# Will this change to a Trainium2 kernel pass its check?

The kernel runs 3 model parts in a row (internvit, dcn, santa) on the 8 cores of one Trainium2 chip. It is written with Tile and Bass and kept as a source tree under src/, which a build step joins into one file. The check builds it, runs it in the instruction-level simulator with the race detector on, and compares the outputs with a reference. The source before the change passes.

## The change

~~~diff
--- a/src/dcn/flow.py
+++ b/src/dcn/flow.py
@@ -10,10 +10,10 @@
     env.exchange.scatter(sb["dcn_hid1r"][:], sb["dcn_hid1"][:])
 def branches(env):
     ring, norm = env.banks.ring("dcn"), Norm(env, env.banks.ring("dcn_small"))
-    env.stream.enter("dcn_cross1", depth=8, behind="third left", upto="sa_wdown_1")
+    env.stream.enter("dcn_cross1", depth=8, behind="third left")
     rest.cross1(env, ring, norm)
     rest.deep2(env, ring, norm)
-    env.stream.enter("dcn_deep2", depth=8, after=["dcn_hid2s"], upto="sa_wdown_3")
+    env.stream.enter("dcn_deep2", depth=8, after=["dcn_hid2s"], upto="sa_wdown_4")
     norm.inverse()
     return ring, norm
 def last(env, ring, norm):
@@ -21,5 +21,5 @@
     y0 = results.FirstHalfOfY0(env)
     y0.turn()
     y0.copy(0)
-    return y0, rest.deep3(env, ring, {3: [lambda: results.turn_second_half_of_y0(env)]})
+    return y0, rest.deep3(env, ring, {3: [lambda: results.rows_of_y0s_second_half(env)]})
 
--- a/src/internvit/back.py
+++ b/src/internvit/back.py
@@ -28,7 +28,6 @@
     finish.total(env, 0, env.banks.ring("iv_small"))
     env.exchange.gather(env.sb["dcn_xT"][:], env.sb["iv_yT0"][:], "R p c t -> S p R c t")
     mlp.down(env, 1, banks)
-    send_part(env, 1)
     warm.keep(env, banks[2], 2, env.sb["iv_hid1_0"][:])
 def finish_second(env):
     finish.total(env, 1, env.banks.ring("y0_1"))
--- a/src/internvit/plan.py
+++ b/src/internvit/plan.py
@@ -60,8 +60,8 @@
     out += halves("iv_h2all", [128, 8, 8, 64], BF16, ("iv_values", "iv_proj1"), up)
     for m in range(4):
         out += [Buf(f"iv_hid{b}_{m}", [128, 512], BF16, up[b], down[b]) for b in (0, 1)]
-    out += halves("iv_part", [128, 8, 8, 64], BF16, down, ("iv_up1", "dcn_cross1"))
-    out += halves("iv_recv", [128, 8, 512], BF16, ("iv_proj1", "iv_up1"), finish)
+    out += halves("iv_part", [128, 8, 8, 64], BF16, down, ("iv_up1", "dcn_deep2"))
+    out += halves("iv_recv", [128, 8, 512], BF16, ("iv_proj1", "dcn_cross1"), finish)
     out += [Buf("iv_yT0", [128, 8, 64], BF16, "iv_finish0", "dcn_cross1"), Buf("iv_yT1", [128, 8, 64], BF16, "iv_finish1", "dcn_deep3")]
     return out
 
--- a/src/results.py
+++ b/src/results.py
@@ -33,11 +33,12 @@
         env.nc.gpsimd.memset(env.sb[yT][:, :, PAIR:], 0.0)
 def turn_y1(env):
     copy_twice(env, Y1, Y1.turn(env, env.banks.ring("y1"), env.sb["dcn_y1"]), env.nc.scalar.copy)
-def turn_second_half_of_y0(env):
+def rows_of_y0s_second_half(env):
     copy_twice(env, Y0[1], Y0[1].turn(env, env.banks.ring("y0_1"), [env.sb["iv_yT1"]]), env.nc.scalar.copy)
-def send_second_half_of_y0(env):
+    send(env, Y0[1])
+def send_y1(env):
     env.nc.gpsimd.keepalive_nop([env.nc.gpsimd.lower_ap(env.sb["sa_hall"][:])])
-    send(env, Y0[1])
+    send(env, Y1)
 def send(env, rows):
     env.exchange.send_to_zero(rows.slots(env), rows.whole(env), rows.mine(env))
 def store_y1(env):
--- a/src/santa/flow.py
+++ b/src/santa/flow.py
@@ -25,12 +25,13 @@
     results.turn_y1(env)
     y0.turn()
     y0.copy(3)
-    results.send_second_half_of_y0(env)
     y0.store([(results.Y0[1], env.outs[0], CUTS[1])], ["sa_hall"])
     results.clear_y2(env)
-def perceptron(env):
+    return statistics
+def perceptron(env, statistics):
     sb, banks = env.sb, env.banks.ids("sa_up")
-    results.send(env, results.Y1)
+    statistics.send()
+    results.send_y1(env)
     warm.keep(env, env.banks.ids("sa_warm")[0], 2, sb["sa_wup_0"][:, 0, 0:512])
     spread = norm.Spread(env)
     spread.combine()
--- a/src/santa/norm.py
+++ b/src/santa/norm.py
@@ -29,7 +29,8 @@
             self.nc.tensor.matmul(out, self.weights, self.sb["sa_sq"][:, m, :], start=m == 0, stop=m == HALF - 1)
         for i, ps in enumerate((self.means, self.squares)):
             self.nc.scalar.copy(stats[:, i, :], ps[0:1].rearrange("p s t -> p (s t)"))
-        self.env.exchange.gather(self.sb["sa_statsr"][:], stats[:], "R p k t -> S p R k t")
+    def send(self):
+        self.env.exchange.gather(self.sb["sa_statsr"][:], self.sb["sa_stats"][:], "R p k t -> S p R k t")
 class Spread:
     def __init__(self, env):
         self.env, self.nc, self.sb = env, env.nc, env.sb
--- a/src/santa/plan.py
+++ b/src/santa/plan.py
@@ -16,7 +16,7 @@
         Buf("sa_c", [128, 8, 48], BF16, "sa_norm", "sa_norm"),
         Buf("sa_sq", [128, 8, 48], BF16, "sa_norm", "sa_norm"),
         Buf("sa_stats", [1, 2, 48], F32, "sa_norm", "sa_finish"),
-        Buf("sa_statsr", [1, 8, 2, 48], F32, "dcn_cross1", "sa_up"),
+        Buf("sa_statsr", [1, 8, 2, 48], F32, "sa_norm", "sa_up"),
         Buf("sa_scratch", [1, 2, 4, 48], F32, "sa_up", "sa_up"),
         Buf("sa_rows", [1, 2, 4, 48], F32, "sa_up", "sa_up"),
         Buf("sa_rows_parts", [1, 2, 2, 4, 48], BF16, "sa_up", "sa_up"),
--- a/src/schedule.py
+++ b/src/schedule.py
@@ -57,14 +57,15 @@
         front.attention(env, units, steps, folds)
     with meet([sb[n][:] for n in ("iv_h2all1", "iv_recv0")], 2, "second"):
         back.first_half(env)
-    with meet([sb[n][:] for n in ("dcn_xT", "iv_recv1", "dcn_hid1r", "dcn_x1r")], 4, "third"):
+    with meet([sb[n][:] for n in ("dcn_xT", "dcn_x1r", "dcn_hid1r")], 3, "third"):
         back.second_half(env)
         dcn_flow.columns(env)
     env.order.mark("third left", env.exchange.left)
-    with meet([sb[n][:] for n in ("dcn_statsr", "dcn_hid2s", "sa_hall", "sa_statsr", results.Y0[1].name)], 6, "fourth"):
+    with meet([sb[n][:] for n in ("iv_recv1", "dcn_statsr", "dcn_hid2s", results.Y0[1].name, "sa_hall")], 6, "fourth"):
+        back.send_part(env, 1)
         ring, norm = dcn_flow.branches(env)
         back.finish_second(env)
-        sa_flow.tokens(env, norm, *dcn_flow.last(env, ring, norm))
-    with meet([sb[n][:] for n in (results.Y1.name, "sa_recv0", "sa_recv1", results.Y2[0].name)], 5, "fifth"):
-        sa_flow.perceptron(env)
+        statistics = sa_flow.tokens(env, norm, *dcn_flow.last(env, ring, norm))
+    with meet([sb[n][:] for n in ("sa_statsr", results.Y1.name, "sa_recv0", "sa_recv1", results.Y2[0].name)], 6, "fifth"):
+        sa_flow.perceptron(env, statistics)
 
~~~

## Review

The diff moves sends between the meets of src/schedule.py and changes their counts, for example iv_recv1 leaves the third meet and joins the fourth. This look asks how meet is defined in src/schedule.py and what surrounds the changed hunk.

~~~text
$ cat -n src/schedule.py | sed -n '1,75p'
1	from contextlib import ExitStack
2	from src import results
3	from src.common import consts, vectors
4	from src.common.arena import Arena
5	from src.common.banks import Banks
6	from src.common.env import Env
7	from src.common.kinds import ENG, PSUM
8	from src.common.tables import LN_EXP
9	from src.dcn import config as dcn_config
10	from src.dcn import first as dcn_first
11	from src.dcn import flow as dcn_flow
12	from src.dcn import plan as dcn_plan
13	from src.dcn import weights as dcn_weights
14	from src.internvit import back, front, qkv
15	from src.internvit import config as iv_config
16	from src.internvit import plan as iv_plan
17	from src.internvit import weights as iv_weights
18	from src.santa import config as sa_config
19	from src.santa import flow as sa_flow
20	from src.santa import plan as sa_plan
21	from src.santa import weights as sa_weights
22	STAGES = ["load", "iv_norm", "iv_values", "iv_attend0", "iv_proj0", "iv_proj1", "iv_up0", "iv_down0"]
23	STAGES += ["iv_up1", "iv_finish0", "iv_down1", "dcn_first", "dcn_cross1", "dcn_deep2", "iv_finish1", "dcn_deep3", "dcn_join"]
24	STAGES += ["sa_norm", "sa_up", "sa_down", "sa_finish"]
25	def run(tc, ins, outs):
26	    with ExitStack() as stack:
27	        pool = stack.enter_context(tc.tile_pool(name="arena", bufs=1))
28	        psum = stack.enter_context(tc.tile_pool(name="banks", bufs=1, space=PSUM))
29	        weights = iv_weights.weights(ins) + dcn_weights.weights(ins) + sa_weights.weights(ins)
30	        bufs = consts.buffers(STAGES[0], STAGES[-1]) + vectors.buffers(STAGES[0], STAGES[-1])
31	        bufs += iv_plan.buffers() + dcn_plan.buffers() + sa_plan.buffers() + results.buffers()
32	        bufs += [b for w in weights for b in w.buffers()]
33	        env = Env(tc, ins, outs, Arena(pool, STAGES, bufs), Banks(psum, iv_plan.BANKS, dcn_plan.BANKS, sa_plan.BANKS))
34	        env.stream.add(iv_weights.first_loads(ins), weights)
35	        stack.enter_context(tc.manual_schedule(engines={ENG.PE, ENG.Activation, ENG.DVE, ENG.Pool, ENG.SP}))
36	        setup(env)
37	        layers(env)
38	def setup(env):
39	    env.tables.use(LN_EXP)
40	    env.rank.on(env.nc.scalar)
41	    env.stream.enter("load", depth=8, upto="dcn_wd2_7")
42	    iv_weights.early_vectors(env)
43	    qkv.prepare(env)
44	    for page, prefix, names in (
45	        (0, "internvit", iv_config.VECTORS),
46	        (0, "dcn", dcn_config.VECTORS),
47	        (1, "dcn", dcn_config.MORE_VECTORS),
48	        (1, "santa", sa_config.VECTORS),
49	    ):
50	        for v in names:
51	            env.vectors.load(page, f"{prefix}_{v}", env.ins[f"{prefix}_{v}"][:], env.nc.gpsimd)
52	def layers(env):
53	    sb, meet = env.sb, env.exchange.open
54	    units, steps = front.keys_and_values(env)
55	    with meet([sb[n][:] for n in ("iv_mixr0", "iv_mixr1", "iv_h2all0")], 3, "first"):
56	        folds = [lambda: dcn_first.fold(env, "dcn_wd1"), lambda: dcn_first.fold(env, "dcn_wc0"), lambda: dcn_first.bias_plus_one(env)]
57	        front.attention(env, units, steps, folds)
58	    with meet([sb[n][:] for n in ("iv_h2all1", "iv_recv0")], 2, "second"):
59	        back.first_half(env)
60	    with meet([sb[n][:] for n in ("dcn_xT", "iv_recv1", "dcn_hid1r", "dcn_x1r")], 4, "third"):
61	        back.second_half(env)
62	        dcn_flow.columns(env)
63	    env.order.mark("third left", env.exchange.left)
64	    with meet([sb[n][:] for n in ("dcn_statsr", "dcn_hid2s", "sa_hall", "sa_statsr", results.Y0[1].name)], 6, "fourth"):
65	        ring, norm = dcn_flow.branches(env)
66	        back.finish_second(env)
67	        sa_flow.tokens(env, norm, *dcn_flow.last(env, ring, norm))
68	    with meet([sb[n][:] for n in (results.Y1.name, "sa_recv0", "sa_recv1", results.Y2[0].name)], 5, "fifth"):
69	        sa_flow.perceptron(env)
~~~

Line 53 shows that meet is env.exchange.open, and lines 22-24 give the stage order that plans lifetimes. The import list names src.common modules, so this look follows env.exchange: how does open use the buffer list and the count?

~~~text
$ cat -n src/common/exchange.py | sed -n '1,80p'
1	from contextlib import contextmanager
2	from src.common.rank import CORES, GROUP
3	from src.common.routes import Route, arms
4	class Exchange:
5	    def __init__(self, tc):
6	        self.tc, self.cc, self.left = tc, None, None
7	    @contextmanager
8	    def open(self, landing, transfers, stream):
9	        with self.tc.collective(replica_groups=GROUP, shared_outs=landing, sems=transfers + 1, stream=stream) as self.cc:
10	            self.used, self.sources, self.counted = 0, [], 0
11	            yield
12	            assert self.used == transfers, (self.used, transfers)
13	            if len(self.sources) > self.counted:
14	                self.leave()
15	    def leave(self):
16	        new, self.counted = self.sources[self.counted :], len(self.sources)
17	        inc = len(new) * self.tc.nc.gpsimd.remote_dma_broadcast_local_sem_inc
18	        self.left = self.cc.wait_inc(self.cc.sems[0], inc, acquire_for_writing=new, block_collective=True)
19	    def next_sem(self):
20	        self.used += 1
21	        return self.cc.sems[self.used]
22	    def _broadcast(self, out, mine, **form):
23	        sem = self.next_sem()
24	        inc = self.cc.remote_dma_broadcast_einops(out, mine, remote_sem=sem, local_sem=self.cc.sems[0], **form)
25	        self.sources.append(mine)
26	        self.cc.wait_inc(sem, inc, acquire=[out])
27	    def gather(self, out, mine, pattern="R p f -> S p R f"):
28	        self._broadcast(out, mine, repeat=pattern)
29	    def scatter(self, out, mine, pattern="R p S f -> S p R f"):
30	        self._broadcast(out, mine, rearrange=pattern)
31	    def swap(self, landing, mine, slots=False, ahead=None):
32	        sem, local = self.next_sem(), self.next_sem() if ahead is True else None
33	        for arm, rank in arms(self.tc):
34	            to, out = Route(arm, rank ^ 1), landing[:, rank % 2, :] if slots else landing
35	            self.cc.remote_dma(out, mine, remote_sem=sem, local_sem=local, pid=to.pid, routing_id=to.routing_id, dma_engine_mask=to.engines)
36	            self.cc.wait_inc(sem, Route(arm, rank, rank ^ 1).engines.bit_count(), acquire=[landing])
37	            if ahead not in (None, True):
38	                left, source = ahead
39	                self.cc.wait_inc(left, to.engines.bit_count(), acquire_for_writing=[source], block_collective=True)
40	        return local, mine
41	    def send_to_zero(self, slots, whole, mine):
42	        sem = self.next_sem()
43	        for arm, rank in arms(self.tc):
44	            to = Route(arm, 0)
45	            if rank:
46	                self.cc.remote_dma(slots[rank], mine, remote_sem=sem, pid=to.pid, routing_id=to.routing_id, dma_engine_mask=to.engines)
47	            else:
48	                arrivals = sum(Route(arm, 0, sender).engines.bit_count() for sender in range(1, CORES))
49	                self.cc.wait_inc(sem, arrivals, acquire=[whole])
~~~

The listing shows sems[0] beside the counted semaphores, an assertion on how many of these were taken, and a leave wait on sems[0] counting broadcasts only (line 25); swap with ahead=True takes two semaphores (line 32), and send_to_zero has no local semaphore. This look asks where the transfers, leave, marks and stream entries named in the diff stand in src/.

~~~text
$ grep -rnE 'exchange\.|\.leave\(|\.mark\(|stream\.|send_part|Spread|Statistics|statistics|sa_stats|results\.|cc\b' src
src/internvit/proj.py:21:        pairs = [(env.stream.chunk("iv_wo", r)[:, m * 128 : (m + 1) * 128], env.sb[f"iv_mixr{half}"][:, r, :]) for r in range(8)]
src/internvit/mlp.py:14:            lhsT = self.env.stream.chunk("iv_wup", c)[:, m * 128 : (m + 1) * 128]
src/internvit/mlp.py:22:        pairs = [(env.stream.chunk("iv_wup", c)[:, m * 128 : (m + 1) * 128], h2[:, :, c, :]) for c in range(CHUNKS)]
src/internvit/mlp.py:31:        pairs = [(env.stream.chunk("iv_wdown", k)[:, n * 128 : (n + 1) * 128], hid[k]) for k in range(4)]
src/internvit/front.py:16:        self.env.exchange.gather(sb[f"iv_h2all{half}"][:], sb[f"iv_h2{half}"][:], "R p c t -> S p R c t")
src/internvit/front.py:65:    env.exchange.scatter(sb[f"iv_mixr{half}"][:], sb["iv_mixT"][:, half])
src/internvit/front.py:67:        env.stream.enter("iv_attend0", depth=8, after=["iv_mixr0"], upto="dcn_wd3_7")
src/internvit/front.py:69:        env.stream.enter("iv_up0", depth=8, after=["iv_h2all0", "iv_mixr1"], upto="sa_wup_7")
src/internvit/fold.py:9:        accumulate(nc, ps[:, m : m + 1], [(env.stream.chunk("iv_wup", c)[:, m * 128 : (m + 1) * 128], sb["iv_bm"][:, c : c + 1]) for c in range(CHUNKS)])
src/internvit/scores.py:17:        self.scores, self.acc, self.rows = {}, {}, {}
src/internvit/scores.py:46:            self.acc[u] = self.mixed.next([128, 512])
src/internvit/scores.py:48:        self.nc.tensor.matmul(self.acc[u][:], lhsT, self.sb[f"iv_pt{tick % 4}"][:], start=t == 0, stop=t == 7)
src/internvit/scores.py:51:        acc, inv = self.acc.pop(u), self.sb["iv_inv"]
src/internvit/scores.py:53:        softmax.inverse(self.env, inv[mine, 0, :], acc[sums, :], inv[mine, 1, :])
src/internvit/scores.py:56:            self.nc.vector.tensor_mul(out, pick(acc[mine, :], half, first, n, row), pick(inv[mine, 0, :], half, first, n, row))
src/internvit/back.py:5:def send_part(env, half):
src/internvit/back.py:6:    env.exchange.scatter(env.sb[f"iv_recv{half}"][:], env.sb[f"iv_part{half}"][:].rearrange("p s n t -> p s (n t)"))
src/internvit/back.py:23:    send_part(env, 0)
src/internvit/back.py:29:    env.exchange.gather(env.sb["dcn_xT"][:], env.sb["iv_yT0"][:], "R p c t -> S p R c t")
src/internvit/back.py:31:    send_part(env, 1)
src/schedule.py:31:        bufs += iv_plan.buffers() + dcn_plan.buffers() + sa_plan.buffers() + results.buffers()
src/schedule.py:34:        env.stream.add(iv_weights.first_loads(ins), weights)
src/schedule.py:41:    env.stream.enter("load", depth=8, upto="dcn_wd2_7")
src/schedule.py:53:    sb, meet = env.sb, env.exchange.open
src/schedule.py:63:    env.order.mark("third left", env.exchange.left)
src/schedule.py:64:    with meet([sb[n][:] for n in ("dcn_statsr", "dcn_hid2s", "sa_hall", "sa_statsr", results.Y0[1].name)], 6, "fourth"):
src/schedule.py:68:    with meet([sb[n][:] for n in (results.Y1.name, "sa_recv0", "sa_recv1", results.Y2[0].name)], 5, "fifth"):
src/dcn/first.py:23:    first = accumulate(nc, ps[:], [(env.stream.chunk(weight, c)[:, m * 128 : (m + 1) * 128], sb["dcn_xT"][:, :, c, :]) for c in range(8)])
src/dcn/first.py:25:        env.order.mark(weight, first)
src/dcn/norm.py:37:    def statistics(self):
src/dcn/norm.py:48:        return self.env.exchange.swap(sb["dcn_statsr"][:], stats[:], ahead=True)
src/dcn/flow.py:8:    env.exchange.scatter(sb["dcn_x1r"][:], sb["dcn_x1"][:])
src/dcn/flow.py:10:    env.exchange.scatter(sb["dcn_hid1r"][:], sb["dcn_hid1"][:])
src/dcn/flow.py:13:    env.stream.enter("dcn_cross1", depth=8, behind="third left", upto="sa_wdown_1")
src/dcn/flow.py:16:    env.stream.enter("dcn_deep2", depth=8, after=["dcn_hid2s"], upto="sa_wdown_3")
src/dcn/flow.py:21:    y0 = results.FirstHalfOfY0(env)
src/dcn/flow.py:24:    return y0, rest.deep3(env, ring, {3: [lambda: results.turn_second_half_of_y0(env)]})
src/dcn/rest.py:7:    pairs = [(env.stream.chunk(weight, c)[:, cols], part) for c, part in enumerate(x)]
src/dcn/rest.py:32:            ahead = norm.statistics()
src/dcn/rest.py:37:    env.exchange.swap(env.sb["dcn_hid2s"][:], hid2, slots=True, ahead=ahead)
(77 lines in all)
~~~

The exchange lines do not say how a tile is placed or freed. Line 33 of src/schedule.py builds Arena from STAGES and the buffers, so this look asks how Arena turns the two stages of a Buf into an address and a lifetime.

~~~text
$ cat -n src/common/arena.py | sed -n '1,80p'
1	import random
2	from src.common.kinds import size_of
3	ALIGN = 64
4	SMALL = 2048
5	PROLOGUE = 3
6	LIMIT = 207 * 1024
7	class Buf:
8	    def __init__(self, name, shape, dtype, first, last, need=None, early=None):
9	        self.name, self.shape, self.dtype, self.first, self.last = name, list(shape), dtype, first, last
10	        self.need, self.early = need, early
11	    def bytes(self):
12	        n = size_of(self.dtype)
13	        for d in self.shape[1:]:
14	            n *= d
15	        return -(-n // ALIGN) * ALIGN
16	class Plan:
17	    def __init__(self, bufs, stages, seed):
18	        self.at = {s: i for i, s in enumerate(stages)}
19	        self.stages = stages
20	        self.placed, self.offset, self.born = [], {}, {}
21	        fixed, rng = [b for b in bufs if b.first is not None], random.Random(seed)
22	        rng.shuffle(fixed)
23	        weight = {b.name: b.bytes() * rng.uniform(1, 8) for b in fixed}
24	        fixed.sort(key=lambda b: (self.at[b.last] < PROLOGUE, -weight[b.name]))
25	        fits = all(self.put(b, self.at[b.first]) for b in fixed)
26	        born, self.lateness = 0, 0 if fits else float("inf")
27	        for b in bufs if fits else ():
28	            if b.first is None:
29	                tries = range(max(born, self.at[b.early]), self.at[b.need] + 1)
30	                born = next((s for s in tries if self.put(b, s)), len(stages))
31	                self.lateness += born * b.bytes() if born < len(stages) else float("inf")
32	    def put(self, b, born):
33	        last, n = self.at[b.last], b.bytes()
34	        assert born <= last, b.name
35	        busy = sorted((o, o + m) for o, m, lo, hi in self.placed if lo <= last and born <= hi)
36	        gaps, end = [], 0
37	        for o, e in busy + [(LIMIT, LIMIT)]:
38	            if o - end >= n:
39	                gaps.append((end, o))
40	            end = max(end, e)
41	        if not gaps:
42	            return False
43	        small = n < SMALL and b.first is not None
44	        spot = gaps[-1][1] - n if small else gaps[0][0] if b.first is None else min(gaps, key=lambda g: g[1] - g[0])[0]
45	        self.placed.append((spot, n, born, last))
46	        self.offset[b.name], self.born[b.name] = spot, self.stages[born]
47	        return True
48	def best_plan(bufs, stages, tries=200):
49	    plan = min((Plan(bufs, stages, seed) for seed in range(tries)), key=lambda p: p.lateness)
50	    assert plan.lateness < float("inf"), "arena: no plan fits"
51	    return plan
52	class Arena:
53	    def __init__(self, pool, stages, bufs):
54	        self.pool = pool
55	        self.bufs = {b.name: b for b in bufs}
56	        assert len(self.bufs) == len(bufs), "two buffers of one name"
57	        self.plan = best_plan(bufs, stages)
58	        self.tiles = {}
59	    def __getitem__(self, name):
60	        if name not in self.tiles:
61	            b = self.bufs[name]
62	            self.tiles[name] = self.pool.tile(b.shape, b.dtype, name=name, tag=name, offset=self.plan.offset[name])
63	        return self.tiles[name]
~~~

The grep printed 40 of 77 lines and located the transfers up to dcn_hid2s; the arena lines place tiles by stage overlap, from a seeded search. The diff moves the Y0[1] and Y1 sends in src/results.py. Which tiles and stages do these rows use, and what guards a send without local semaphore?

~~~text
$ cat -n src/results.py | sed -n '1,80p'
1	from src.common.kinds import ENG
2	from src.common.routes import arms
3	from src.common.rows import PairedRows, Rows, SplitRows
4	from src.common.tokens import CUTS
5	from src.santa.config import PAIR
6	Y0 = (PairedRows("y0_0", 1024), PairedRows("y0_1", 1024))
7	Y1, Y2 = SplitRows("y1", 1024), (Rows("y2", 0, 512), Rows("y2", 64, 512))
8	def buffers():
9	    out = [Y0[0].landing("iv_finish1", "sa_finish"), Y0[1].landing("dcn_cross1", "sa_finish"), Y0[1].own("iv_finish1", "sa_up")]
10	    for rows in (Y1, Y2[0]):
11	        out += [rows.landing("sa_norm", "sa_finish"), rows.own("sa_norm", "sa_finish")]
12	    return out
13	def copy_twice(env, rows, ps, first):
14	    first(rows.mine(env), ps)
15	    env.nc.vector.tensor_copy(rows.slots(env)[0], ps)
16	class FirstHalfOfY0:
17	    def __init__(self, env):
18	        self.env, self.ring, self.turned = env, env.banks.ring("y0_0"), []
19	    def turn(self):
20	        q, xT = len(self.turned), self.env.sb["dcn_xT"]
21	        self.turned.append(Y0[0].turn(self.env, self.ring, [xT[:, 2 * q + d] for d in (0, 1)]))
22	    def copy(self, q):
23	        self.env.nc.scalar.copy(self.env.sb["y0_0"][:, q, :], self.turned[q])
24	    def store(self, others, after):
25	        for _, rank in arms(self.env.tc, (ENG.SP,)):
26	            if rank == 0:
27	                self.env.nc.sync.keepalive_nop([self.env.nc.sync.lower_ap(self.env.sb[n][:]) for n in after])
28	                Y0[0].store(self.env, self.env.outs[0], CUTS[0])
29	                for rows, out, cuts in others:
30	                    rows.store(self.env, out, cuts)
31	def clear_y2(env):
32	    for yT in ("sa_yT0", "sa_yT1"):
33	        env.nc.gpsimd.memset(env.sb[yT][:, :, PAIR:], 0.0)
34	def turn_y1(env):
35	    copy_twice(env, Y1, Y1.turn(env, env.banks.ring("y1"), env.sb["dcn_y1"]), env.nc.scalar.copy)
36	def turn_second_half_of_y0(env):
37	    copy_twice(env, Y0[1], Y0[1].turn(env, env.banks.ring("y0_1"), [env.sb["iv_yT1"]]), env.nc.scalar.copy)
38	def send_second_half_of_y0(env):
39	    env.nc.gpsimd.keepalive_nop([env.nc.gpsimd.lower_ap(env.sb["sa_hall"][:])])
40	    send(env, Y0[1])
41	def send(env, rows):
42	    env.exchange.send_to_zero(rows.slots(env), rows.whole(env), rows.mine(env))
43	def store_y1(env):
44	    for _, rank in arms(env.tc, (ENG.SP,)):
45	        if rank == 0:
46	            Y1.store(env, env.outs[1], CUTS[0])
47	def send_y2(env, half):
48	    rows = Y2[half]
49	    copy_twice(env, rows, rows.turn(env, env.banks.ring("y2"), env.sb[f"sa_yT{half}"]), env.nc.vector.tensor_copy)
50	    send(env, rows)
51	def store_y2(env):
52	    for _, rank in arms(env.tc, (ENG.SP, ENG.Activation)):
53	        for i, rows in enumerate(Y2 if rank == 0 else ()):
54	            rows.store(env, env.outs[2], i, PAIR, (env.nc.sync, env.nc.scalar))
~~~

The arena lines give no order of instructions; that comes from the flows. The diff changes tokens and perceptron in src/santa/flow.py. In which order do gathers, copies, sends and stores stand there around the changed lines?

~~~text
$ cat -n src/santa/flow.py | sed -n '1,70p'
1	from src import results
2	from src.common import warm
3	from src.common.tables import GELU
4	from src.common.tokens import CUTS
5	from src.santa import finish, mlp, norm
6	from src.santa.config import MINE, OTHERS
7	def tokens(env, dcn, y0, deep):
8	    norm.prepare(env)
9	    halves = [(slice(4 * g, 4 * g + 4), ps) for g, ps in enumerate(deep)]
10	    for chunks, ps in halves:
11	        dcn.join(MINE, chunks, ps)
12	        norm.gain(env, chunks)
13	    env.exchange.gather(env.sb["sa_hall"][:], env.sb["sa_x"][:], "R p c t -> S p R c t")
14	    env.stream.enter("sa_norm", depth=8, after=["sa_hall"])
15	    statistics = norm.Statistics(env, env.banks.ring("sa_small"))
16	    statistics.mean()
17	    for chunks, ps in halves:
18	        for others in OTHERS:
19	            dcn.join(others, chunks, ps)
20	    y0.turn()
21	    statistics.variance()
22	    y0.copy(1)
23	    y0.turn()
24	    y0.copy(2)
25	    results.turn_y1(env)
26	    y0.turn()
27	    y0.copy(3)
28	    results.send_second_half_of_y0(env)
29	    y0.store([(results.Y0[1], env.outs[0], CUTS[1])], ["sa_hall"])
30	    results.clear_y2(env)
31	def perceptron(env):
32	    sb, banks = env.sb, env.banks.ids("sa_up")
33	    results.send(env, results.Y1)
34	    warm.keep(env, env.banks.ids("sa_warm")[0], 2, sb["sa_wup_0"][:, 0, 0:512])
35	    spread = norm.Spread(env)
36	    spread.combine()
37	    env.tables.use(GELU)
38	    first = mlp.FirstUnits(env, banks[:3])
39	    spread.spread(env.banks.ring("sa_spread"))
40	    first.finish()
41	    mlp.up(env, banks[3:] + banks[:3], range(3, 8))
42	    results.store_y1(env)
43	    for half in (0, 1):
44	        mlp.down(env, half, env.banks.ids("sa_down"))
45	        env.exchange.scatter(sb[f"sa_recv{half}"][:], sb[f"sa_part{half}"][:].rearrange("p s n t -> p s (n t)"))
46	    warm.keep(env, env.banks.ids("sa_warm")[0], 8, sb["sa_wdown_0"][:, 0, 0:512])
47	    ring = env.banks.ring("sa_total")
48	    for half in (0, 1):
49	        finish.total(env, half, ring)
50	        results.send_y2(env, half)
51	        warm.keep(env, env.banks.ids("sa_warm")[0], 5 * (1 - half), sb["sa_wdown_0"][:, 0, 0:512])
52	    results.store_y2(env)
~~~

The Y0[1] and Y1 pieces are sent without local semaphore, and sa_hall stands in a keepalive before the send. iv_part1 now ends at dcn_deep2 though its leave may come at the end of the fourth meet. Does any line of src/ call leave earlier, and who reads iv_part, behind or left?

~~~text
$ grep -rnE 'leave\b|\.left|behind|iv_part|iv_yT1|acquire|keepalive|Buf\(.*"(iv_finish1|dcn_deep3|dcn_join|dcn_deep2)"|halves\(' src
src/internvit/mlp.py:28:    part, groups = sb[f"iv_part{half}"], []
src/internvit/plan.py:17:def halves(name, shape, dtype, first, last):
src/internvit/plan.py:52:    out += halves("iv_mixr", [128, 8, 64], BF16, ("iv_values", "iv_values"), ("iv_proj0", "iv_up0"))
src/internvit/plan.py:53:    out += halves("iv_xb", [128, 8, 64], F32, ("iv_attend0", "iv_attend0"), normed)
src/internvit/plan.py:54:    out += halves("iv_xbb", [128, 8, 64], F32, ("iv_attend0", "iv_attend0"), finish)
src/internvit/plan.py:55:    out += halves("iv_x1", [128, 8, 64], BF16, proj, normed)
src/internvit/plan.py:56:    out += halves("iv_c", [128, 8, 64], BF16, proj, normed)
src/internvit/plan.py:57:    out += halves("iv_sq", [128, 8, 64], BF16, proj, normed)
src/internvit/plan.py:58:    out += halves("iv_inv_m", [128, 2, 64], F32, proj, normed)
src/internvit/plan.py:59:    out += halves("iv_h2", [128, 8, 64], BF16, proj, down)
src/internvit/plan.py:60:    out += halves("iv_h2all", [128, 8, 8, 64], BF16, ("iv_values", "iv_proj1"), up)
src/internvit/plan.py:63:    out += halves("iv_part", [128, 8, 8, 64], BF16, down, ("iv_up1", "dcn_cross1"))
src/internvit/plan.py:64:    out += halves("iv_recv", [128, 8, 512], BF16, ("iv_proj1", "iv_up1"), finish)
src/internvit/plan.py:65:    out += [Buf("iv_yT0", [128, 8, 64], BF16, "iv_finish0", "dcn_cross1"), Buf("iv_yT1", [128, 8, 64], BF16, "iv_finish1", "dcn_deep3")]
src/internvit/back.py:6:    env.exchange.scatter(env.sb[f"iv_recv{half}"][:], env.sb[f"iv_part{half}"][:].rearrange("p s n t -> p s (n t)"))
src/schedule.py:63:    env.order.mark("third left", env.exchange.left)
src/dcn/flow.py:13:    env.stream.enter("dcn_cross1", depth=8, behind="third left", upto="sa_wdown_1")
src/dcn/plan.py:10:        Buf("dcn_hid1r", [128, 8, 256], BF16, "iv_up1", "dcn_deep2"),
src/dcn/plan.py:20:        Buf("dcn_sq", [128, 8, 128], BF16, "dcn_cross1", "dcn_deep2"),
src/dcn/plan.py:21:        Buf("dcn_ss", [128, 128], F32, "dcn_deep2", "dcn_deep2"),
src/dcn/plan.py:22:        Buf("dcn_stats", [128, 2, 128], F32, "dcn_deep2", "sa_norm"),
src/dcn/plan.py:24:        Buf("dcn_hid2", [128, 512], BF16, "dcn_deep2", "sa_norm"),
src/dcn/plan.py:25:        Buf("dcn_hid2s", [128, 2, 512], BF16, "dcn_cross1", "dcn_deep3"),
src/dcn/plan.py:26:        Buf("dcn_scratch", [128, 2, 128], F32, "iv_finish1", "sa_norm"),
src/dcn/plan.py:27:        Buf("dcn_total", [128, 128], F32, "iv_finish1", "sa_norm"),
src/dcn/plan.py:28:        Buf("dcn_inv", [128, 128], F32, "iv_finish1", "sa_norm"),
src/dcn/plan.py:29:        Buf("dcn_t", [128, 8, 128], F32, "iv_finish1", "sa_norm"),
src/dcn/plan.py:30:        Buf("dcn_u", [128, 8, 128], F32, "iv_finish1", "sa_norm"),
src/dcn/plan.py:31:        Buf("dcn_y1", [128, 8, 128], BF16, "dcn_join", "sa_finish"),
src/common/stream.py:30:    def enter(self, stage, depth=1, behind=None, after=(), upto=None):
src/common/stream.py:35:            self.issue([(self.env.sb[name][:], src) for name, src in now], depth, behind, [self.env.sb[n][:] for n in after], f"stream_{now[0][0]}")
src/common/stream.py:36:    def issue(self, loads, depth, behind, after, name):
src/common/stream.py:39:            if behind:
src/common/stream.py:40:                self.env.order.hold(section, behind)
src/common/stream.py:42:                nc.sync.keepalive_nop([nc.sync.lower_ap(ap) for ap in after])
src/common/order.py:9:        self.tc.add_manual_dep(inst, self.marks[name].name, SYNC, reason=f"held behind {name}")
src/common/exchange.py:6:        self.tc, self.cc, self.left = tc, None, None
src/common/exchange.py:14:                self.leave()
src/common/exchange.py:15:    def leave(self):
src/common/exchange.py:18:        self.left = self.cc.wait_inc(self.cc.sems[0], inc, acquire_for_writing=new, block_collective=True)
(48 lines in all)
~~~

The leave wait uses acquire_for_writing and block_collective, and the landing tiles come in as shared_outs; src/ does not show what these do. This look asks which files and lines of the libraries define them.

~~~text
$ grep -rnE 'acquire_for_writing|block_collective|shared_outs' lib/concourse
(library or docs, not printed)
~~~

The shown 40 of 48 lines include the iv_part1 bound in src/internvit/plan.py line 63 and no leave outside src/common/exchange.py, but the list was cut. The library grep pointed to lib/concourse/tile.py lines 733-801. What happens to writers of a source or landing before its wait?

~~~text
$ cat -n lib/concourse/tile.py | sed -n '736,812p'
(library or docs, not printed)
~~~

The answer is that a wait_inc with acquire_for_writing holds this core's later writes of the named buffers, and that a local_sem slot gains its count from this core's sends that no longer need their sources. Hazards: a successor in iv_part1's bytes before the fourth leave; Y0[1] ahead of sa_hall; landing starts. The grep pointed to lib/concourse/open_sends.py line 656: what is said of an earlier writer?

~~~text
$ cat -n lib/concourse/open_sends.py | sed -n '605,675p'
(library or docs, not printed)
~~~

Those lines concern REBASE over open local_sem counts and showed nothing of an earlier writer of a source. The earlier grep also pointed to lib/concourse/tile.py lines 607-679: what does it require of sources and resets?

~~~text
$ cat -n lib/concourse/tile.py | sed -n '604,683p'
(library or docs, not printed)
~~~

Those lines answer that Tile does not track when a local_sem send completes, so a dependency on the send alone does not wait for its completion, and that SwitchCoreId itself adds no REBASE, though an If that sends inside its arm does; what arms uses stays unread. The leave then names iv_part1 after its last stage. What do the docs say of a tile placed by offset= over an older one?

~~~text
$ grep -rnE 'offset=|overlapping tile|overlaps? (a|an|the|another|older|earlier).*tile|released tile|stale tile|older tile|after its release' docs
(library or docs, not printed)
~~~

The docs grep, cut in its lines, says that Tile makes the first write of an overlapping tile wait for tiles written earlier there; whether a use traced later counts was not shown. Open hazards: who lies in iv_part1's bytes, and whether leave holds that tile. The check is to show whether iv_part1's early end deadlocks, races or passes.

## Verdict

1. The change moves the iv_part1 scatter from the third meet to the fourth; src/internvit/plan.py line 63 lets iv_part1 end at dcn_deep2. 2. Before, it was among the third meet's sources, and leave (exchange.py lines 13-18) waited for them before the fourth meet; its last stage was dcn_cross1. 3. Now it shares sems[0] with the sa_x gather. No other caller of leave was printed, in a cut list, so its wait likely stands at the end of the fourth meet, after the sa_x gather, and names iv_part1. 4. The arena may give its bytes to tiles from iv_finish1 on, among them dcn_scratch, dcn_total, dcn_inv, dcn_t and dcn_u (src/dcn/plan.py lines 26-30), y0_0 or Y0[1]'s own rows, or weights. The chosen offsets were not read; an overlap is likely. 5. The docs say that an overlapping tile's first write waits for tiles written earlier there. If the leave counts as iv_part1's last use, a tile needed before the sa_x gather waits for a leave queued behind that gather: a cycle. If it does not count, nothing in tile.py lines 632-639 orders the write behind the send's completion, possibly a data race; this remains open. 6. Landing starts at dcn_cross1 and sa_norm match the meets that open there. The sends of Y0[1] and Y1 keep their waits on arrival; REBASE stays open because arms was not read. The cycle weighs most.

Forecast: deadlock.

## The check

~~~text
tile_stack_internvit_dcn_santa.py: 51 modules, 1696 lines
E   concourse.bass_interp.DeadlockException: Deadlock detected!
E   Tile y0_0_4605 (needed by I-4606, InstTensorCopy from src/results.py:23) is waiting for a slot of tag 'y0_0' (without tag= or offset=, a tile's tag is its name) of pool 'arena' (bufs=1); live tiles on the bytes of that tag's free slots: iv_part1_1552.
E   Tile dcn_u_4584 (needed by I-4585, InstTensorTensor from src/dcn/norm.py:62) is waiting for a slot of tag 'dcn_u' (without tag= or offset=, a tile's tag is its name) of pool 'arena' (bufs=1); live tiles on the bytes of that tag's free slots: iv_part1_1552.
E   If tiles on the same bytes must be live at the same time, give one of them other bytes, for example with offset= or a larger ring window.
Core 0 deadlocked waiting for tile slot y0_0_4605 (space=SB, bytes=1048576, tag=Some("y0_0_arena_95")) in I-4606
Core 0 deadlocked waiting for tile slot dcn_u_4584 (space=SB, bytes=524288, tag=Some("dcn_u_arena_95")) in I-4585
(cores stuck: [0]; every core's waits and its program are in check.log)
1 failed
~~~

## Finding the cause

The output showed that y0_0 and dcn_u wait for bytes still held by iv_part1, a deadlock of tile slots. To find a point for an earlier leave, this look asks where dcn_u is written in src/dcn/norm.py and what stands before it.

~~~text
$ cat -n src/dcn/norm.py | sed -n '20,80p'
20	        z = self.product(ps, slice(0, FIRST))
21	        self.nc.vector.tensor_add(self.sb["dcn_x2"][:], z, self.sb["dcn_x1own"][:, :FIRST])
22	    def pivot(self):
23	        nc, sb, pivot, out = self.nc, self.sb, self.sb["dcn_pivot"], self.means[:, 0, :]
24	        for m in range(FIRST):
25	            nc.tensor.matmul(out, self.env.consts.mean[FIRST * 128][:], sb["dcn_x2"][:, m, :], start=m == 0, stop=m == FIRST - 1)
26	        nc.scalar.copy(pivot[:], out)
27	        nc.vector.tensor_sub(sb["dcn_x1p"][:], sb["dcn_x1own"][:, FIRST:], repeat(pivot[:], 1, MINE - FIRST))
28	    def rest(self, ps, chunks):
29	        z = self.product(ps, chunks)
30	        self.nc.vector.tensor_add(self.c[:, chunks], z, self.sb["dcn_x1p"][:, chunks.start - FIRST : chunks.stop - FIRST])
31	        self.square(chunks)
32	    def center_first(self):
33	        self.nc.vector.tensor_sub(self.c[:, :FIRST], self.sb["dcn_x2"][:], repeat(self.sb["dcn_pivot"][:], 1, FIRST))
34	        self.square(slice(0, FIRST))
35	    def square(self, chunks):
36	        self.nc.scalar.activation(self.sq[:, chunks], self.c[:, chunks], ACT.Square)
37	    def statistics(self):
38	        nc, sb, weights = self.nc, self.sb, self.env.consts.mean[MINE * 128][:]
39	        mean, stats, ss = self.means[:, 1, :], sb["dcn_stats"], sb["dcn_ss"]
40	        for m in range(FIRST, MINE):
41	            if m == FIRST + 2:
42	                self._squares(range(0, m), weights)
43	            nc.tensor.matmul(mean, weights, self.c[:, m, :], start=m == FIRST, stop=m == MINE - 1)
44	        self._squares(range(FIRST + 2, MINE), weights)
45	        nc.vector.tensor_add(stats[:, 0, :], mean, sb["dcn_pivot"][:])
46	        nc.scalar.activation(ss[:], mean, ACT.Square)
47	        nc.vector.tensor_sub(stats[:, 1, :], self.squares[:], ss[:])
48	        return self.env.exchange.swap(sb["dcn_statsr"][:], stats[:], ahead=True)
49	    def _squares(self, chunks, weights):
50	        for m in chunks:
51	            self.nc.tensor.matmul(self.squares[:], weights, self.sq[:, m, :], start=m == 0, stop=m == MINE - 1)
52	    def gain(self):
53	        g = self.env.vectors.spread("dcn_g_n", 2 * OWN)
54	        self.nc.vector.tensor_mul(self.c[:], self.c[:], g)
55	    def inverse(self):
56	        sb, total = self.sb, self.sb["dcn_total"][:]
57	        mine, other, scratch = (sb[f"dcn_{n}"][:] for n in ("stats", "statsr", "scratch"))
58	        halves.combine(self.env, sb["dcn_inv"][:], total, scratch, mine, other, EPS)
59	        self.nc.vector.scalar_tensor_tensor(total, total, 0.5, sb["dcn_pivot"][:], ALU.mult, ALU.subtract)
60	    def scale(self):
61	        sb, t, u = self.sb, self.sb["dcn_t"][:], self.sb["dcn_u"][:]
62	        self.nc.vector.tensor_mul(u, repeat(sb["dcn_total"][:], 1, MINE), self.env.vectors.spread("dcn_g_n", 2 * OWN))
63	        self.nc.vector.tensor_sub(t, self.c[:], u)
64	        self.nc.vector.tensor_mul(u, t, repeat(sb["dcn_inv"][:], 1, MINE))
65	    def join(self, tokens, chunks, deep):
66	        u, y1 = (sides(self.sb[name][:])[:, chunks, :, tokens] for name in ("dcn_u", "dcn_y1"))
67	        self.nc.vector.tensor_add(y1, u, sides(deep[:])[:, :, :, tokens])
~~~

The deadlock names src/results.py line 23 and src/dcn/norm.py line 62 behind iv_part1. The transfers between the iv_part1 scatter and those writes were grepped in src/dcn/rest.py lines 32 and 37. In what order do they stand there?

~~~text
$ cat -n src/dcn/rest.py | sed -n '1,60p'
1	from src.common.kinds import ACT, ds
2	from src.common.matmul import accumulate
3	from src.common.tokens import OWN
4	PAIR = 2 * OWN
5	def chunk(env, out, weight, x, biases, m):
6	    cols = slice(m * 128, (m + 1) * 128)
7	    pairs = [(env.stream.chunk(weight, c)[:, cols], part) for c, part in enumerate(x)]
8	    accumulate(env.nc, out, pairs + [env.vectors.bias_pair(b, m, PAIR) for b in biases])
9	def arrived(env, name):
10	    return [env.sb[name][:, r, 128 * j : 128 * j + 128] for r in range(8) for j in (0, 1)]
11	def cross1(env, ring, norm):
12	    nc, sb = env.nc, env.sb
13	    at = (env.rank.on(nc.vector) % 2) * 4
14	    nc.vector.tensor_copy(sb["dcn_x1own"][:].rearrange("p (r j) t -> p r (j t)", j=2), sb["dcn_x1r"][:, ds(at, 4), :])
15	    for chunks in (slice(0, 4), slice(4, 6), slice(6, 8)):
16	        ps = ring.next([128, chunks.stop - chunks.start, PAIR])
17	        for m in range(chunks.start, chunks.stop):
18	            chunk(env, ps[:, m - chunks.start, :], "dcn_wc1", arrived(env, "dcn_x1r"), ["dcn_b_c1"], m)
19	        if chunks.start == 0:
20	            norm.first(ps)
21	            continue
22	        if chunks.start == 4:
23	            norm.pivot()
24	        norm.rest(ps, chunks)
25	        if chunks.start == 4:
26	            norm.center_first()
27	def deep2(env, ring, norm):
28	    ps, hid2 = ring.next([128, 4, PAIR]), env.sb["dcn_hid2"][:]
29	    for m in range(4):
30	        chunk(env, ps[:, m, :], "dcn_wd2", arrived(env, "dcn_hid1r"), ["dcn_b_d2"], m)
31	        if m == 0:
32	            ahead = norm.statistics()
33	            norm.gain()
34	    env.nc.scalar.activation(hid2, ps[:].rearrange("p m t -> p (m t)"), ACT.Relu)
35	    own = ds(env.rank.on(env.nc.vector) % 2, 1)
36	    env.nc.vector.tensor_copy(env.sb["dcn_hid2s"][:, own, :].rearrange("p o n -> p (o n)"), hid2)
37	    env.exchange.swap(env.sb["dcn_hid2s"][:], hid2, slots=True, ahead=ahead)
38	def deep3(env, ring, between):
39	    x = [env.sb["dcn_hid2s"][:, c // 4, c % 4 * PAIR : (c % 4 + 1) * PAIR] for c in range(8)]
40	    deep = []
41	    for m in range(8):
42	        if m % 4 == 0:
43	            deep.append(ring.next([128, 4, PAIR]))
44	        chunk(env, deep[-1][:, m % 4, :], "dcn_wd3", x, ["dcn_b_d3", "dcn_b_n"], m)
45	        for work in between.get(m, []):
46	            work()
47	    return deep
~~~

The diff enters the weight stream at dcn_deep2 with upto sa_wdown_4, and a load placed in iv_part1's bytes would also need the leave. The grep showed enter at src/common/stream.py line 30. Does enter issue loads born after its stage, or stop there?

~~~text
$ cat -n src/common/stream.py | sed -n '1,55p'
1	from collections import Counter
2	from src.common.arena import Buf
3	from src.common.kinds import BF16
4	RING = 8
5	class Weight:
6	    def __init__(self, name, w, need, last, per=1, early="load", folded=None):
7	        self.name, self.w, self.per = name, w, per
8	        self.k, self.n = w.shape
9	        self.early, self.need, self.last, self.folded = early, need, last, folded
10	    def buffers(self):
11	        n, shape, whole = self.k // 128 // self.per, [128, self.per, self.n], (self.last, self.need)
12	        ends = [(self.folded, self.folded) if self.folded and 2 * i >= n else whole for i in range(n)]
13	        return [Buf(f"{self.name}_{i}", shape, BF16, None, *ends[i], self.early) for i in range(n)]
14	    def loads(self):
15	        rows = 128 * self.per
16	        for i in range(self.k // rows):
17	            yield f"{self.name}_{i}", self.w[i * rows : (i + 1) * rows, :].rearrange("(c p) n -> p c n", p=128)
18	class Stream:
19	    def __init__(self, env):
20	        self.env = env
21	        self.sems = [env.tc.alloc_semaphore(f"stream{i}") for i in range(RING)]
22	        self.turn = 0
23	        self.waiting, self.per = [], {}
24	    def add(self, first, weights):
25	        self.per = {w.name: w.per for w in weights}
26	        self.waiting = first + [load for w in weights for load in w.loads()]
27	    def chunk(self, name, c):
28	        per = self.per[name]
29	        return self.env.sb[f"{name}_{c // per}"][:, c % per, :]
30	    def enter(self, stage, depth=1, behind=None, after=(), upto=None):
31	        plan, names = self.env.sb.plan, [name for name, _ in self.waiting]
32	        n = next((i for i, name in enumerate(names) if name == upto or plan.at[plan.born[name]] > plan.at[stage]), len(names))
33	        now, self.waiting = self.waiting[:n], self.waiting[n:]
34	        if now:
35	            self.issue([(self.env.sb[name][:], src) for name, src in now], depth, behind, [self.env.sb[n][:] for n in after], f"stream_{now[0][0]}")
36	    def issue(self, loads, depth, behind, after, name):
37	        nc, counts, flying, done = self.env.nc, Counter(), [], {}
38	        with self.env.tc.tile_critical(name=name, done=done) as section:
39	            if behind:
40	                self.env.order.hold(section, behind)
41	            if after:
42	                nc.sync.keepalive_nop([nc.sync.lower_ap(ap) for ap in after])
43	            for out, src in loads:
44	                if len(flying) >= depth:
45	                    nc.sync.wait_ge(*flying[-depth])
46	                sem = self.sems[self.turn % RING]
47	                self.turn += 1
48	                counts[sem.num] += 16
49	                flying.append((sem, counts[sem.num]))
50	                nc.sync.dma_start(out=out, in_=src).then_inc(sem, 16)
51	                done[flying[-1]] = [out, *after]
52	                after = []
~~~

REBASE stayed open because arms was not read; src/common/exchange.py line 3 imports it from src.common.routes. An iv_part1 scatter left open across swap would matter if arms uses If or Switch. Which construct does arms use?

~~~text
$ cat -n src/common/routes.py | sed -n '1,50p'
1	from concourse.libnrt import TRN2_NUM_CORES_PER_NODE, PhysicalAddress, get_dma_mask_from_physical, logical_to_physical_core_id
2	from src.common.kinds import ENG
3	from src.common.rank import CORES
4	ARMS = 4 * TRN2_NUM_CORES_PER_NODE
5	class Route:
6	    def __init__(self, arm, to, sender=None):
7	        first = arm.logical % TRN2_NUM_CORES_PER_NODE // CORES * CORES
8	        physical = [logical_to_physical_core_id(first + r, arm.node_id_4 & 1, trn_type="TRN2") for r in range(CORES)]
9	        self.pid, self.routing_id = PhysicalAddress.from_phys(physical[to]).pnc, arm.pa.rid
10	        self.engines = get_dma_mask_from_physical(physical[arm.logical % CORES if sender is None else sender], physical[to])
11	def arms(tc, engines=(ENG.Pool,)):
12	    for arm in tc.SwitchCoreId(list(engines), n=ARMS):
13	        yield arm, arm.logical % CORES
~~~

The deadlock output names y0_0_4605 and dcn_u_4584 as waiting, and points to check.log for the waits of every core. What does check.log say of the other waiting instructions?

~~~text
$ grep -rnE 'iv_part1|exchange.py|sa_x|waiting' check.log
2:Core 0, ins I-4586, InstTensorTensor from src/dcn/norm.py:63 deadlocked waiting for instruction I-4585, InstTensorTensor from src/dcn/norm.py:62 to complete in instruction I-4586
3:Core 0, ins I-4587, InstTensorTensor from src/dcn/norm.py:64 deadlocked waiting for instruction I-4585, InstTensorTensor from src/dcn/norm.py:62 to complete in instruction I-4587
4:Core 0, ins I-4587, InstTensorTensor from src/dcn/norm.py:64 deadlocked waiting for instruction I-4586, InstTensorTensor from src/dcn/norm.py:63 to complete in instruction I-4587
5:Core 0, ins I-4658, InstTensorCopy from src/results.py:14 deadlocked waiting for instruction I-4606, InstTensorCopy from src/results.py:23 to start in instruction I-4658
6:Core 0, ins I-4659, InstTensorCopy from src/results.py:15 deadlocked waiting for instruction I-4658, InstTensorCopy from src/results.py:14 to complete in instruction I-4659
7:Core 0, ins I-4659, InstTensorCopy from src/results.py:15 deadlocked waiting for instruction I-4587, InstTensorTensor from src/dcn/norm.py:64 to start in instruction I-4659
8:Core 0, ins I-4660, BassTileSwitchBlock from src/common/routes.py:12 deadlocked waiting for instruction I-4659, InstTensorCopy from src/results.py:15 to complete in instruction I-4660
9:Core 0, ins I-4660, BassTileSwitchBlock from src/common/routes.py:12 deadlocked waiting for instruction I-4658, InstTensorCopy from src/results.py:14 to complete in instruction I-4660
10:Core 0, ins I-5215, InstTensorCopy from src/santa/norm.py:9 deadlocked waiting for instruction I-4659, InstTensorCopy from src/results.py:15 to start in instruction I-5215
11:Core 0, ins I-5216, InstTensorCopy from src/santa/norm.py:9 deadlocked waiting for instruction I-5215, InstTensorCopy from src/santa/norm.py:9 to start in instruction I-5216
12:Core 0, ins I-5218, InstTensorTensor from src/dcn/norm.py:67 deadlocked waiting for instruction I-4587, InstTensorTensor from src/dcn/norm.py:64 to complete in instruction I-5218
13:Core 0, ins I-5218, InstTensorTensor from src/dcn/norm.py:67 deadlocked waiting for instruction I-5216, InstTensorCopy from src/santa/norm.py:9 to start in instruction I-5218
14:Core 0, ins I-5219, InstTensorTensor from src/santa/norm.py:13 deadlocked waiting for instruction I-5218, InstTensorTensor from src/dcn/norm.py:67 to complete in instruction I-5219
15:Core 0, ins I-5220, InstTensorTensor from src/dcn/norm.py:67 deadlocked waiting for instruction I-4587, InstTensorTensor from src/dcn/norm.py:64 to complete in instruction I-5220
16:Core 0, ins I-5220, InstTensorTensor from src/dcn/norm.py:67 deadlocked waiting for instruction I-5219, InstTensorTensor from src/santa/norm.py:13 to start in instruction I-5220
17:Core 0, ins I-5221, InstTensorTensor from src/santa/norm.py:13 deadlocked waiting for instruction I-5220, InstTensorTensor from src/dcn/norm.py:67 to complete in instruction I-5221
[cut]
~~~

The log shows that y0_0 and dcn_u wait for iv_part1's bytes, and its printed lines show src/santa/norm.py line 13 waiting behind both through other instructions; arms uses SwitchCoreId, and enter stops at loads born after its stage. Does an executed leave before norm.inverse free iv_part1 in time?

The message names y0_0 (src/results.py:23) and dcn_u (src/dcn/norm.py:62), which need bytes still held by iv_part1. Both start at iv_finish1, and src/internvit/plan.py now ends iv_part1 at dcn_deep2. The change sends iv_part1 in the fourth meet through back.send_part(env, 1) in src/schedule.py; its source is released by leave in src/common/exchange.py, which open calls at the end of that meet, after the sa_x gather. The printed lines of check.log show src/santa/norm.py:13 waiting for src/dcn/norm.py:67, and that for dcn_u at norm.py:64; src/santa/flow.py lines 11-13 trace these ahead of the sa_x gather. So iv_part1 waits for a leave traced behind the gather, and the gather waits for tiles on iv_part1's bytes. Before the change the leave of the third meet stood ahead of both writers.

~~~diff
--- a/src/dcn/flow.py
+++ b/src/dcn/flow.py
@@ -14,6 +14,7 @@
     rest.cross1(env, ring, norm)
     rest.deep2(env, ring, norm)
     env.stream.enter("dcn_deep2", depth=8, after=["dcn_hid2s"], upto="sa_wdown_4")
+    env.exchange.leave()
     norm.inverse()
     return ring, norm
 def last(env, ring, norm):
~~~

The leave after the deep2 swaps waits for iv_part1's broadcast alone, so its bytes are free before tiles of iv_finish1 are written, and the final leave counts the sa_x broadcast alone. The build should find no cycle and the check likely passes; an unseen fault elsewhere in the change would be the exception.

~~~text
tile_stack_internvit_dcn_santa.py: 51 modules, 1697 lines
Relative error of output 0 in the simulator: 3.244e-03
Relative error of output 1 in the simulator: 5.148e-03
Relative error of output 2 in the simulator: 5.715e-03
1 passed
~~~

## Why

The change sends iv_part1 in the fourth meet and ends its lifetime at dcn_deep2 in src/internvit/plan.py. Its leave (src/common/exchange.py) then stood at the end of that meet, behind the sa_x gather. At the build, Tile's scheduler found y0_0 and dcn_u waiting for bytes where iv_part1 was still live; in check.log, src/santa/norm.py:13, traced ahead of that gather, waits through src/dcn/norm.py:67 and 64 for the write of dcn_u at line 62. One added line, env.exchange.leave() before norm.inverse() in src/dcn/flow.py, made the check pass with the rest of the change kept; the runs do not separate the two tiles. In these runs, the kernel failed with iv_part1's leave traced behind the writes of y0_0 and dcn_u, and passed with it traced ahead of both.

Read before the verdict: src/schedule.py:1-75, src/common/exchange.py:1-80, src/common/arena.py:1-80, src/results.py:1-80, src/santa/flow.py:1-70, lib/concourse/tile.py:736-812, lib/concourse/open_sends.py:605-675, lib/concourse/tile.py:604-683.
